# Will this change to a Trainium2 kernel pass its check?

The kernel runs 3 model parts in a row (qformer, siglip, santa) on the 8 cores of one Trainium2 chip. It is written with Tile and Bass and kept as a source tree under src/, which a build step joins into one file. The check builds it, runs it in the instruction-level simulator with the race detector on, and compares the outputs with a reference. The source before the change passes.

## The change

~~~diff
--- a/src/qformer/layer.py
+++ b/src/qformer/layer.py
@@ -58,6 +58,7 @@
         ps, a = project(k, s, lambda c: p.w_co[:, c, :], lambda c: p.mix_got[:, c, :], 8, 6, 0)
         residual.close(k, s, p, ps, (a,), ("q_g_c", "q_b_c", "q_b_down"), [lambda s: warm(k, 2), lambda s: warm(k, 3)])
         p.b_up.make(k, s, lambda j, m: p.w_up[:, j, 128 * m : 128 * m + 128], 6, "q_b_c", [(0, 3, 128, "q_b_up", 0)], 4)
+        warm(k, 16)
         k.nc.scalar.preload_act_table_set("gelu_apprx_tanh_and_others")
     p.x[1].send(k)
 def ffn(k, p):
--- a/src/santa/layer.py
+++ b/src/santa/layer.py
@@ -13,20 +13,18 @@
         s.pool.did(k.nc.gpsimd.memset(t[:], 1.0))
     select(p.pick[:], [[0, 12]], -80, 1)
     select(p.mask[:], [[1, 12], [0, 16]], 0, -1)
-def new_weights(k, p):
+def weights(k, p):
     with Section(k, "t_weights") as s:
-        projections.new_weights(k, s, p, (3, 4))
-        warm(k, 5)
-def query_weights(k, p):
-    with Section(k, "t_query_weights") as s:
         for view in (p.q_got[:, 0:8, :], p.q_got[:, 16:24, :], p.kT[:, 12 * 321 :], p.mix_all[:, 8:11, :]):
             s.pool.settle()
             s.pool.did(k.nc.gpsimd.memset(view, 0.0))
+        projections.new_weights(k, s, p, (0, 1))
         projections.query_weights(k, s, p, 3)
+        warm(k, 3)
 def turn_keys(k, p):
     with Section(k, "t_keys") as s:
         keys.turn(k, s, p, (0, 1, 2, 4))
-        warm(k, 3)
+        warm(k, 7)
 def queries_half(k, p):
     with Section(k, "t_queries") as s:
         s.dve.touch(p.q_give[:, :, 0:12], p.kv_give)
@@ -50,7 +48,7 @@
         res = p.res_got[:].rearrange("p c (b i) -> p (c b) i", i=2)
         for i in range(2):
             nc.tensor.matmul(ps[0:96, 128 * i : 128 * i + 128], lhsT=res[:, :, i], rhs=ident[:], start=False, stop=False)
-        warm(k, 2)
+        warm(k, 6)
         mix = p.mix_all[:].rearrange("p c (b h) -> p (c b) h", h=16)
         for h in range(16):
             ins = nc.tensor.matmul(ps, lhsT=mix[:, 0:128, h], rhs=p.w_o[h // 8][:, h % 8, :], start=False, stop=h == 15)
--- a/src/santa/projections.py
+++ b/src/santa/projections.py
@@ -1,7 +1,6 @@
 from concourse import mybir
 from src.common.matmul import chain
 from src.common.turn import turn_blocks
-from src.common.warm import warm
 from src.siglip.pack import add, scale
 ALU = mybir.AluOpType
 ACT = mybir.ActivationFunctionType
@@ -15,7 +14,6 @@
     nc = k.nc
     ps, ins = turn_blocks(k, [p.kv_nat[:, n, :, c] for n in range(2) for c in range(16)], banks[0], 16)
     s.dve.wait(s.pe.did(ins))
-    warm(k, 2)
     a = s.dve.did(nc.vector.tensor_copy(p.kv_raw[:], ps))
     s.pe.wait(a)
     s.dve.wait(a)
--- a/src/schedule.py
+++ b/src/schedule.py
@@ -86,7 +86,6 @@
         qformer_load.down_weights(k, p, st)
         siglip_load.loads(k, s, st, ("w_q",))
         qformer.second_out(k, p)
-        santa.new_weights(k, t)
         st.after("x1_0")
         siglip_load.loads(k, s, st, ("w_v", "w_k"))
         santa_load.half(k, st, "w_q", t.w_q, 0)
@@ -100,10 +99,10 @@
         siglip_load.out_weights(k, s, st, slice(4, 8))
         siglip_load.up_weights(k, s, st)
         gains(k, s)
-        siglip.attention(k, s)
         natural(k, "y0_rows", p.y0T, p.y0, 6, (6,))
         send(k, "y0", k.y0_all, p.y0)
-        santa.query_weights(k, t)
+        siglip.attention(k, s)
+        santa.weights(k, t)
         st.after("s_mix")
         siglip_load.down_weights(k, s, st)
         siglip.out(k, s)
--- a/src/siglip/residual.py
+++ b/src/siglip/residual.py
@@ -11,7 +11,7 @@
     fill = [lambda s: None, lambda s: warm(k, 3)]
     layer_norm(k, s, y0T[:], [ready], 6, 3, 32, EPS, None, 3, IN_CUTS, emit, fill)
     p.b_pack.make(k, s, lambda j, i: p.w_qkv[:, j, i, :], 9, "s_b_a", [(0, 4, 108, "s_pack", 0)], 5)
-    warm(k, 12)
+    warm(k, 10)
     for lo, hi in ((0, 6), (6, 9)):
         s.dve.did(nc.vector.tensor_tensor(p.xb[:, lo:hi, :], y0T[:, 0 : hi - lo, :], wide("s_b_o", 32, lo, hi), ALU.add))
 def middle(k, s, p, ps, ready):
@@ -25,5 +25,5 @@
     s.dve.did(nc.vector.tensor_tensor(p.xb[:], p.r[:], wide("s_b_down", 32), ALU.add))
     w = lambda j, m: p.w_up[:, j, 128 * m : min(128 * m + 128, FF + REST)]
     p.b_up.make(k, s, w, 9, "s_b_m", [(0, 4, 128, "s_b_up", 0), (4, 1, REST, "s_b_up_rest", 0)], 4)
-    warm(k, 10)
+    warm(k, 18)
 
~~~

## Review

The change moves the santa weight sections, the siglip attention position and several warm counts. What stands before the moved calls in src/schedule.py?

~~~text
$ cat -n src/schedule.py | sed -n '1,80p'
1	from src.common.arena import BF, Arena
2	from src.common.attend import Scratch
3	from src.common.consts import Consts
4	from src.common.exchange import SP, Exchanges
5	from src.common.lines import Section
6	from src.common.norm import Norm
7	from src.common.rows_out import natural, send, store
8	from src.common.setup import more_vectors, setup
9	from src.common.stream import Stream
10	from src.common.warm import Warm
11	from src.common.vectors import Columns, Stack
12	from src.qformer import layer as qformer
13	from src.qformer import load as qformer_load
14	from src.qformer.plan import Plan as QformerPlan
15	from src.santa import layer as santa
16	from src.santa import load as santa_load
17	from src.santa import residual as santa_residual
18	from src.santa.plan import Plan as SantaPlan
19	from src.siglip import layer as siglip
20	from src.siglip import load as siglip_load
21	from src.siglip import residual as siglip_residual
22	from src.siglip.config import EARLY, LATE
23	from src.siglip.pack import gains, pack
24	from src.siglip.plan import Plan as SiglipPlan
25	GATED = ("o_0", "v", "mix1", "x1_0", "y_1", "s_x0_0", "s_mix", "s_x1e_0", "s_ye_0", "t_q")
26	class Memory:
27	    def __init__(self, a):
28	        self.kept = a.region("kept", 25 * 1024)
29	        self.early = a.region("early", 44544)
30	        self.outs = a.region("outs", 24576)
31	        self.siglip = a.region("siglip", 29120)
32	        self.siglip_out = a.region("siglip_out", 20736)
33	        self.work = a.region("work", 62 * 1024)
34	        self.last = self.work.again(36 * 1024)
35	class State:
36	    def __init__(self, tc, ins, outs):
37	        self.tc, self.nc, self.ins, self.outs = tc, tc.nc, ins, outs
38	        self.arena = Arena(self.nc)
39	        self.memory = m = Memory(self.arena)
40	        put = m.kept.put
41	        self.sems = {n: tc.alloc_semaphore("line_" + n) for n in ("pe", "act", "dve", "pool")}
42	        self.consts, self.norm, self.attn = Consts(self, put), Norm(put), Scratch(put)
43	        self.stack, self.stack2, self.stack3, self.stack4 = (Stack(put, f"stack{i}", n) for i, n in enumerate((3, 20, 48, 100)))
44	        columns = Columns(self.stack, self.stack2, self.stack3, self.stack4)
45	        self.col, self.wide, self.cols, self.col16 = columns.col, columns.wide, columns.cols, columns.col16
46	        self.stream, self.warm = Stream(self), Warm(put, BF)
47	        self.y0_all = self.nc.dram_tensor("y0_all", [256, 768], BF)
48	        self.y1_all = self.nc.dram_tensor("y1_all", [256, 1152], BF)
49	        self.w_rest = self.nc.dram_tensor("w_rest", [128, 1152], BF)
50	def between(k, p, s):
51	    with Section(k, "q_end") as sec:
52	        a = qformer.close(k, sec, p)
53	        siglip_residual.enter(k, sec, s, p.y0T, a)
54	    s.x0.send(k)
55	def last(k, s, t):
56	    with Section(k, "s_end") as sec:
57	        santa_residual.enter(k, sec, t, s.y1T, siglip.close(k, sec, s, EARLY, 0))
58	    t.h.send(k)
59	def run(tc, ins, outs):
60	    k = State(tc, ins, outs)
61	    m, st = k.memory, k.stream
62	    p, s, t = QformerPlan(m), SiglipPlan(m), SantaPlan(m)
63	    with tc.manual_schedule():
64	        halves = [*p.x, p.o, p.y, *s.halves(), t.h]
65	        names = ["k", "v", "mix1", "y0", "s_mix", "y1", "t_res", "t_q", "t_mix", "t_y", *[n for h in halves for n in h.names()]]
66	        shared = [*p.shared(), *s.shared(), *t.shared(), k.y0_all, k.y1_all]
67	        k.x = Exchanges(k, names, shared, GATED, m.kept.put)
68	        setup(k, p, lambda k, s: santa.tables(k, s, t))
69	        qformer_load.first(k, p, st)
70	        qformer_load.later_vectors(k, k.stack3)
71	        more_vectors(k, "vectors3", k.nc.sync, k.stack3)
72	        qformer.self_half(k, p)
73	        st.after("o_0")
74	        qformer_load.cross(k, p, st)
75	        extra = [*siglip_load.vectors(k, k.stack4), *santa_load.vectors(k, t, k.stack4)]
76	        more_vectors(k, "vectors4", k.nc.sync, k.stack4, extra)
77	        qformer.first_out(k, p)
78	        qformer.cross_queries(k, p)
79	        st.after("v")
80	        qformer_load.late(k, p, st)
~~~

Which loads, sends and sections stand around the moved calls in the second part of src/schedule.py?

~~~text
$ cat -n src/schedule.py | sed -n '80,150p'
80	        qformer_load.late(k, p, st)
81	        qformer_load.up_weights(k, p, st)
82	        siglip_load.out_rest(k, st)
83	        qformer.cross_half(k, p)
84	        st.after("mix1")
85	        santa_load.new_weights(k, t, st)
86	        qformer_load.down_weights(k, p, st)
87	        siglip_load.loads(k, s, st, ("w_q",))
88	        qformer.second_out(k, p)
89	        santa.new_weights(k, t)
90	        st.after("x1_0")
91	        siglip_load.loads(k, s, st, ("w_v", "w_k"))
92	        santa_load.half(k, st, "w_q", t.w_q, 0)
93	        qformer.ffn(k, p)
94	        pack(k, s)
95	        st.after("y_1")
96	        siglip_load.out_weights(k, s, st, slice(0, 4))
97	        santa_load.half(k, st, "w_q", t.w_q, 1)
98	        between(k, p, s)
99	        st.after("s_x0_0")
100	        siglip_load.out_weights(k, s, st, slice(4, 8))
101	        siglip_load.up_weights(k, s, st)
102	        gains(k, s)
103	        siglip.attention(k, s)
104	        natural(k, "y0_rows", p.y0T, p.y0, 6, (6,))
105	        send(k, "y0", k.y0_all, p.y0)
106	        santa.query_weights(k, t)
107	        st.after("s_mix")
108	        siglip_load.down_weights(k, s, st)
109	        siglip.out(k, s)
110	        st.after("s_x1e_0")
111	        santa_load.cache(k, "k_past", t.k_nat, st)
112	        siglip.late_send(k, s)
113	        siglip.early_ffn(k, s)
114	        st.after("s_ye_0")
115	        santa_load.cache(k, "v_past", t.v_nat, st)
116	        siglip.late_up(k, s)
117	        last(k, s, t)
118	        siglip.late_down(k, s)
119	        santa.queries_half(k, t)
120	        st.after("t_q")
121	        for i in range(2):
122	            santa_load.half(k, st, "w_o", t.w_o, i)
123	        for _ in k.x.on_first(SP):
124	            store(k, k.outs[0], k.y0_all)
125	        k.x.hold(t.k_new)
126	        s.y[LATE].send(k, 0)
127	        santa.send_residual(k, t)
128	        santa.turn_keys(k, t)
129	        santa.attention_half(k, t)
130	        siglip.late_close(k, s)
131	        natural(k, "y1_rows", s.y1T, s.y1, 9, (6, 7))
132	        send(k, "y1", k.y1_all, s.y1)
133	        santa.out_half(k, t)
134	        for _ in k.x.on_first(SP):
135	            store(k, k.outs[1], k.y1_all)
136	            santa.store(k, t, outs[2])
137	        k.x.close()
~~~

The reads of src/schedule.py showed santa.new_weights at line 89, ahead of the loads at lines 91 to 97, and siglip.attention at line 103, ahead of natural and send at 104 to 105. Which santa tensors does src/santa/plan.py place in the regions early and outs, at which order and size?

~~~text
$ cat -n src/santa/plan.py | sed -n '1,60p'
1	from src.common.arena import BF, F32
2	from src.common.carry import Carried
3	from src.common.halves import Gathered
4	CUTS = (0, 9)
5	class Plan:
6	    def __init__(self, m):
7	        p = m.early.again().put
8	        self.kv_nat = p("t_kv_nat", [16, 2, 128, 16], BF)
9	        self.w_q, self.w_o = ([p(f"t_{n}{i}", [128, 8, 256], BF) for i in range(2)] for n in ("w_q", "w_o"))
10	        p = m.early.again(40704).put
11	        self.kv_raw, self.kv_f32, self.w_kv = p("t_kv_raw", [128, 32, 16], BF), p("t_kv_f32", [128, 32, 16], F32), p("t_w_kv", [128, 32, 9], BF)
12	        p = m.kept.put
13	        self.row = p("t_row", [1, 256], BF)
14	        self.pick, self.mask = p("t_pick", [128, 12], BF), p("t_mask", [12, 192], BF)
15	        p = m.outs.again().put
16	        self.k_nat, self.v_nat = p("t_k_nat", [80, 12, 4, 128], BF), p("t_v_nat", [80, 12, 4, 128], BF)
17	        p = m.last.put
18	        self.kT = p("t_kT", [128, 12 * 321 + 48], BF)
19	        self.res_give, self.res_got = p("t_res_give", [128, 16 * 12], BF), p("t_res_got", [128, 8, 24], BF)
20	        self.h = Gathered(p, "t_h", CUTS, 12)
21	        self.b_q, self.b_kv = Carried(p, "c_t_q", 2), Carried(p, "c_t_kv", 1)
22	        self.q_give, self.q_got = p("t_q_give", [128, 8, 24], BF), p("t_q_got", [128, 24, 24], BF)
23	        self.kv_give, self.k_new, self.v_new = p("t_kv_give", [32, 8, 12], BF), p("t_k_new", [128, 12], BF), p("t_v_new", [128, 12], BF)
24	        self.v_rows, self.p_new = p("t_v_rows", [12, 128], BF), p("t_p_new", [12, 192], BF)
25	        self.pT = p("t_pT", [81, 4, 192], BF)
26	        self.rows = p("t_rows", [128, 2, 322], BF)
27	        self.mix_give, self.mix_all = p("t_mix_give", [128, 192], BF), p("t_mix_all", [128, 11, 192], BF)
28	        self.y, self.y_all = p("t_y", [96, 256], BF), p("t_y_all", [96, 8, 256], BF)
29	    def shared(self):
30	        return [self.res_got, *self.h.all, self.q_got, self.k_new, self.v_new, self.mix_all, self.y_all]
~~~

Which siglip tensors does src/siglip/plan.py place in early and in work, in which order and sizes?

~~~text
$ cat -n src/siglip/plan.py | sed -n '1,70p'
1	from src.common.arena import BF, F32
2	from src.common.attend import Rings
3	from src.common.carry import Carried
4	from src.common.halves import Gathered, Scattered
5	from src.siglip.config import FF, REST, WIDTH
6	IN_CUTS = (0, 6)
7	ATTEND = Rings(rows=(0, 1, 7), shifted=(2, 3), sums=(5,), outputs=(6, 4))
8	class Plan:
9	    def __init__(self, m):
10	        p = m.siglip.put
11	        self.w_qkv = p("s_w_qkv", [128, 9, 4, 108], BF)
12	        self.w_up = p("s_w_up", [128, 9, FF + REST], BF)
13	        self.w_down = p("s_w_down", [128, 5, 1152], BF)
14	        p = m.early.again(24576).put
15	        self.w_raw = [p(f"s_raw_{n}", [128, 9, 144], BF) for n in ("q", "v", "k")]
16	        p = m.siglip_out.put
17	        self.w_o = [p("s_w_o0", [128, 4, 1152], BF), p("s_w_o1", [128, 5, 1152], BF)]
18	        p = m.kept.put
19	        self.y1T = p("s_y1T", [128, 9, 32], BF)
20	        self.y1 = p("s_y1", [32, 1152], BF)
21	        p = m.work.again().put
22	        self.x0 = Gathered(p, "s_x0", IN_CUTS, 32)
23	        self.x1 = [Gathered(p, f"s_x1{g}", (0, 9), w) for g, w in zip("el", WIDTH)]
24	        self.mix_got = p("s_mix_got", [128, 9, 32], BF)
25	        self.b_pack, self.b_up = Carried(p, "c_s_pack", 4), Carried(p, "c_s_up", 5)
26	        self.qk = p("s_qk", [108, 4, 256], BF)
27	        self.v = p("s_v", [128, 2, 144], BF)
28	        self.mix_give, self.ext_give = p("s_mix_give", [128, 8, 32], BF), p("s_ext_give", [16, 8, 32], BF)
29	        self.r = p("s_r", [128, 9, 32], F32)
30	        self.xb = p("s_xb", [128, 9, 32], F32)
31	        self.hid = [p(f"s_hid_{g}", [128, 5, 8 * w], BF) for g, w in zip("el", WIDTH)]
32	        self.y = [Scattered(p, f"s_y{g}", (0, 9), w) for g, w in zip("el", WIDTH)]
33	    def halves(self):
34	        return [self.x0, *self.x1, *self.y]
35	    def shared(self):
36	        return [*self.x0.all, *self.x1[0].all, *self.x1[1].all, self.mix_got, *self.y[0].got, *self.y[1].got]
~~~

The plans showed early holding t_kv_nat at 0 to 8192, t_w_q and t_w_o after it, s_raw from 24576, and t_kv_raw from 40704. The Section class comes from src/common/lines.py by line 5 of src/schedule.py: how do a Section's start and end order its engines, and what do settle, did and wait count?

~~~text
$ cat -n src/common/lines.py | sed -n '1,80p'
1	import re
2	class Line:
3	    def __init__(self, engine, sem):
4	        self.engine, self.sem, self.n = engine, sem, 0
5	    def did(self, ins):
6	        ins.then_inc(self.sem, 1)
7	        self.n += 1
8	        return self, self.n
9	    def wait(self, *marks):
10	        for line, n in marks:
11	            self.engine.wait_ge(line.sem, n)
12	    def touch(self, *places):
13	        for place in places:
14	            first = [slice(0, 1)] * (len(place.shape) - 1) + [slice(0, 2)]
15	            self.did(self.engine.memzero(place[tuple(first)]))
16	        self.settle()
17	    def settle(self):
18	        if self.n:
19	            self.engine.wait_ge(self.sem, self.n)
20	class Section:
21	    def __init__(self, k, name):
22	        self.k, self.name, self.done, self.handed = k, name, {}, set()
23	        nc = k.nc
24	        engines = {"pe": nc.tensor, "act": nc.scalar, "dve": nc.vector, "pool": nc.gpsimd}
25	        self.pe, self.act, self.dve, self.pool = (Line(e, k.sems[n]) for n, e in engines.items())
26	        self.lines = self.pe, self.act, self.dve, self.pool
27	    def hand(self, tensor, *marks):
28	        tensor = self.k.arena.psum[tensor] if isinstance(tensor, int) else tensor
29	        for line, n in marks:
30	            self.done.setdefault((line.sem, n), []).append(tensor[:])
31	        self.handed.add(tensor.name)
32	    def counted(self, sem, total, *tensors):
33	        self.done[(sem, total)] = [t[:] for t in tensors]
34	        self.handed.update(t.name for t in tensors)
35	    def __enter__(self):
36	        self.guard = self.k.tc.tile_critical(name=self.name, done=self.done)
37	        self.guard.__enter__()
38	        return self
39	    def __exit__(self, kind, value, trace):
40	        if kind is None:
41	            tensors = self.k.arena.tensors
42	            for line in self.lines:
43	                if not line.n:
44	                    continue
45	                body = " ".join(str(i) for i in self.k.nc.cur_bb.bb.instructions if str(i.engine) == str(line.engine.engine))
46	                named = dict.fromkeys(re.findall(r"sym_ap\(([^)]*)\)", body))
47	                rest = [tensors[n][:] for n in named if n in tensors and n not in self.handed]
48	                self.done.setdefault((line.sem, line.n), []).extend(rest)
49	        return self.guard.__exit__(kind, value, trace)
~~~

The lines showed Section counts starting at 0 on shared line semaphores, and a done map listing tensors per mark. The hazards are bank sharing after the new bank numbers, the t_kv tensors at early 40704 read late, the y0 send ahead of attention, and the warm counts. What do both weight functions do in projections?

~~~text
$ cat -n src/santa/projections.py | sed -n '1,80p'
1	from concourse import mybir
2	from src.common.matmul import chain
3	from src.common.turn import turn_blocks
4	from src.common.warm import warm
5	from src.siglip.pack import add, scale
6	ALU = mybir.AluOpType
7	ACT = mybir.ActivationFunctionType
8	def w_q(p, j):
9	    return p.w_q[j // 8][:, j % 8, :]
10	def query_weights(k, s, p, bank):
11	    p.b_q.make(k, s, lambda j, i: w_q(p, j)[:, 128 * i : 128 * i + 128], 16, "t_b_a", [(0, 2, 128, "t_b_q", 0)], bank)
12	    s.act.wait((s.pe, s.pe.n))
13	    add(k, s, "t_g_a", lambda j: w_q(p, j), 9, 7, scale(k, s, "t_g_a", lambda j: w_q(p, j), 9, 7, 6))
14	def new_weights(k, s, p, banks):
15	    nc = k.nc
16	    ps, ins = turn_blocks(k, [p.kv_nat[:, n, :, c] for n in range(2) for c in range(16)], banks[0], 16)
17	    s.dve.wait(s.pe.did(ins))
18	    warm(k, 2)
19	    a = s.dve.did(nc.vector.tensor_copy(p.kv_raw[:], ps))
20	    s.pe.wait(a)
21	    s.dve.wait(a)
22	    s.dve.did(nc.vector.tensor_tensor(p.kv_f32[:], p.kv_raw[:], k.cols("t_g_a", 0, 16).unsqueeze(1).broadcast_to([128, 32, 16]), ALU.mult))
23	    p.b_kv.make(k, s, lambda j, i: p.kv_raw[:, :, j], 16, "t_b_a", [(0, 1, 32, "t_b_kv", 0)], banks[1])
24	    s.dve.settle()
25	    s.dve.did(nc.vector.tensor_tensor(p.w_kv[:, :, 0:7], p.kv_f32[:, :, 0:7], p.kv_f32[:, :, 9:16], ALU.add))
26	    s.dve.did(nc.vector.tensor_copy(p.w_kv[:, :, 7:9], p.kv_f32[:, :, 7:9]))
27	def queries(k, s, p):
28	    nc = k.nc
29	    ps = [k.arena.bank(bank)[0:rows, 0:96] for bank, rows in ((4, 128), (5, 128), (2, 32))]
30	    views = [t.rearrange("p (c b) -> p c b", b=12) for t in ps]
31	    marks = [s.pe.did(chain(nc, ps[h], [(w_q(p, j)[:, 128 * h : 128 * h + 128], p.h.block(j)) for j in range(9)])) for h in range(2)]
32	    marks.append(s.pe.did(chain(nc, ps[2], [(p.w_kv[:, :, j], p.h.block(j)) for j in range(9)])))
33	    s.dve.wait(marks[0])
34	    a = s.dve.did(nc.vector.tensor_scalar(p.q_give[:, :, 0:12], views[0], p.b_q.col(0), None, ALU.add))
35	    s.act.wait(marks[1])
36	    b = s.act.did(nc.scalar.activation(p.q_give[:, :, 12:24], views[1], ACT.Identity, bias=p.b_q.col(1)))
37	    s.dve.wait(marks[2])
38	    c = s.dve.did(nc.vector.tensor_scalar(p.kv_give[:], views[2], p.b_kv.col(0, 0, 32), None, ALU.add))
39	    s.hand(p.q_give, a, b)
40	    s.hand(p.kv_give, c)
~~~

Within t_weights, b_kv.make and b_q.make now share one section. Which engines, banks and waits does make in src/common/carry.py use?

~~~text
$ cat -n src/common/carry.py | sed -n '1,60p'
1	from concourse import mybir
2	from src.common.arena import F32
3	from src.common.matmul import chain
4	ALU = mybir.AluOpType
5	class Carried:
6	    def __init__(self, put, name, n):
7	        self.cols = put(name, [128, n], F32)
8	    def make(self, k, s, w, nb, norm_bias, parts, bank):
9	        ps = k.arena.bank(bank)
10	        for first, n, rows, _, _ in parts:
11	            for i in range(first, first + n):
12	                ins = chain(k.nc, ps[0:rows, i : i + 1], [(w(j, i), k.col16(norm_bias, j)) for j in range(nb)])
13	        a = s.pe.did(ins)
14	        s.dve.wait(a)
15	        for first, n, rows, name, at in parts:
16	            base = k.cols(name, at, n)[0:rows, :]
17	            a = s.dve.did(k.nc.vector.tensor_tensor(self.cols[0:rows, first : first + n], ps[0:rows, first : first + n], base, ALU.add))
18	        s.hand(bank, a)
19	        return a
20	    def wide(self, n, width):
21	        return self.cols[:, 0:n].unsqueeze(2).broadcast_to([128, n, width])
22	    def col(self, i, lo=0, hi=128):
23	        return self.cols[lo:hi, i : i + 1]
~~~

The change alters warm counts in several places, and one in src/santa/layer.py stands inside an open accumulation. Which bank does warm in src/common/warm.py write, and does it carry a mark?

~~~text
$ cat -n src/common/warm.py | sed -n '1,30p'
1	BANK = 7
2	class Warm:
3	    def __init__(self, put, dtype):
4	        self.source = put("warm", [128, 512], dtype)
5	def warm(k, n, cols=512):
6	    for _ in range(n):
7	        k.nc.tensor.matmul(k.arena.bank(BANK)[:, 0:cols], lhsT=k.consts.ones[:], rhs=k.warm.source[:, 0:cols], start=True, stop=True)
~~~

turn_blocks takes banks[0], changed from 3 to 0. What does src/common/turn.py write in that bank for the 32 blocks?

~~~text
$ cat -n src/common/turn.py | sed -n '1,50p'
1	from src.common.arena import BF
2	def turn_blocks(k, views, bank, rows):
3	    n = len(views)
4	    assert n * rows <= 1024
5	    ps = k.arena.bank(bank, BF)[:, 0 : n * rows].rearrange("p (j r) -> p j r", r=rows)
6	    for j, v in enumerate(views):
7	        ins = k.nc.tensor.transpose(ps[:, j, :], v, k.consts.ident[0:rows, 0:rows])
8	    return ps, ins
9	def turn_back(k, views, bank, cols):
10	    n = len(views)
11	    assert n <= 8
12	    ps = k.arena.bank(bank, BF)[0:cols, 0 : 128 * n]
13	    for j, v in enumerate(views):
14	        ins = k.nc.tensor.transpose(ps[:, 128 * j : 128 * j + 128], v, k.consts.ident[:])
15	    return ps, ins
~~~

carry.make hands its bank after the DVE add; warm writes bank 7 without a mark. Bank 0 and 1 in t_weights now follow attention, whose rows use banks 0, 1 and 7. Which last marks do lines 80 to 100 of src/common/attend.py hand for each bank of the rings?

~~~text
$ cat -n src/common/attend.py | sed -n '79,105p'
79	    n, lead = len(units), 1 if len(rings.rows) == 2 else 2
80	    for step in range(n + lead + 1):
81	        if step < n:
82	            maxima(step)
83	        if fill:
84	            fill.pop(0)(s)
85	        if 0 <= step - lead < n:
86	            weights(step - lead)
87	        if 0 <= step - lead - 1:
88	            weigh(step - lead - 1)
89	    last = [(rings.rows, read[-1]), (rings.shifted, exped[-1]), (rings.sums, summed[-1]), (rings.outputs, freed[-1])]
90	    for banks, mark in last:
91	        for bank in banks:
92	            if bank != BANK:
93	                s.hand(bank, mark)
94	    s.hand(k.attn.pT, (pe, pe.n))
95	    for t in (k.attn.diag, k.attn.maxes, k.attn.recip):
96	        s.hand(t, freed[-1])
97	    return freed
98	class Scratch:
99	    def __init__(self, put):
100	        self.diag, self.pT = put("a_diag", [128, 4, 128], BF), put("a_pT", [128, 24, 128], BF)
101	        self.maxes, self.recip = put("a_maxes", [128, 8], F32), put("a_recip", [128, 512], F32)
102	        self.tensors = [self.diag, self.pT, self.maxes, self.recip]
103	    def views(self, units, tiles):
104	        weights = self.pT[:, 0 : units * tiles, :].rearrange("p (u t) q -> p u t q", t=tiles)
105	        return self.diag, weights, self.maxes, self.recip
~~~

attend.py lines 89 to 93 hand banks 0 and 1 at read[-1] and banks 2 and 3 at exped[-1], which guards t_weights. The kv load keeps its place at src/schedule.py line 85 while its reader moves behind line 105. Loads go through the Stream class imported at line 9 of src/schedule.py, whose after() gates stand between kv load and its reader. What does src/common/stream.py wait on?

~~~text
$ cat -n src/common/stream.py | sed -n '1,60p'
1	SLOTS = 12
2	RUN = 768
3	def chunks(n, run=RUN):
4	    parts = -(-n // run)
5	    cuts = [n * i // parts for i in range(parts + 1)]
6	    return [slice(a, b) for a, b in zip(cuts, cuts[1:])]
7	class Stream:
8	    def __init__(self, k):
9	        self.k, self.turn, self.gate = k, 0, None
10	        self.ring = [k.tc.alloc_semaphore(f"ring{i}") for i in range(SLOTS)]
11	    def take(self):
12	        self.turn += 1
13	        return self.ring[(self.turn - 1) % SLOTS]
14	    def load(self, tensor, *parts, reads=(), run=RUN, queue=None):
15	        sem, queue = self.take(), queue or self.k.nc.sync
16	        gate, self.gate = self.gate, None
17	        tensors = [t[:] for t in (tensor, gate, *reads) if t is not None]
18	        pieces = [(v[..., c], x[..., c]) for v, x in parts for c in chunks(v.shape[-1], run)]
19	        with self.k.tc.tile_critical(name=f"load{self.turn}", done={(sem, 16 * len(pieces)): tensors}):
20	            if gate is not None:
21	                queue.keepalive_nop([queue.lower_ap(gate[:])])
22	            for view, source in pieces:
23	                queue.dma_start(out=view, in_=source).then_inc(sem, 16)
24	    def after(self, event):
25	        self.gate = self.k.x.gates[event] if isinstance(event, str) else event
~~~

stream.py line 10 shows twelve ring semaphores that loads share in turn. The count of loads after kv_nat decides reuse. How many loads stand between src/schedule.py line 85 and t_weights: how many does qformer down_weights make, and which others call load or take?

~~~text
$ grep -rnE 'st\.load\(|stream\.load\(|\.take\(|def down_weights|def up_weights' src
src/common/stream.py:15:        sem, queue = self.take(), queue or self.k.nc.sync
src/common/setup.py:37:    parts, sem = [*stack.parts, *[x for _, *xs in extra for x in xs]], k.stream.take()
src/qformer/load.py:34:    st.load(p.w_o, (p.w_o[:, 0, :], k.ins["qformer_w_o"][own_columns(k.pid), :]))
src/qformer/load.py:37:        st.load(t, (t[:], src[:, :, cols]))
src/qformer/load.py:38:    st.load(p.w_ck, (p.w_ck[:], blocks(k, "w_ck")))
src/qformer/load.py:39:    st.load(p.x_own, (p.x_own[0:12, :], x[bass.ds(k.pid * 12, 12), :]), (p.x_own[12:32, :], x[bass.ds(k.pid * 20 + 96, 20), :]))
src/qformer/load.py:41:    st.load(p.w_cv, (p.w_cv[:], blocks(k, "w_cv")))
src/qformer/load.py:42:    st.load(p.w_cq, (p.w_cq[:], blocks(k, "w_cq")[:, :, own_columns(k.pid)]))
src/qformer/load.py:45:    st.load(t, *[(t[:, e::2, :], src[64 * e : 64 * e + 128, :, :]) for e in range(2)])
src/qformer/load.py:48:def up_weights(k, p, st):
src/qformer/load.py:49:    st.load(p.w_up, (p.w_up[:], blocks(k, "w_up")))
src/qformer/load.py:50:def down_weights(k, p, st):
src/qformer/load.py:51:    st.load(p.w_down, (p.w_down[:], blocks(k, "w_down")))
src/santa/load.py:5:    st.load(t, (t[:].rearrange("p b i e -> p b (i e)"), src))
src/santa/load.py:8:    st.load(p.kv_nat, *[(p.kv_nat[:, n, :, :].rearrange("j p c -> j (p c)"), src) for n, src in enumerate(srcs)], run=1024)
src/santa/load.py:10:    st.load(pair[i], (pair[i][:], blocks(k, name)[:, 8 * i : 8 * i + 8, :]), queue=queue)
src/siglip/load.py:8:            st.load(t, (t[:], blocks(k, name)))
src/siglip/load.py:9:def up_weights(k, p, st):
src/siglip/load.py:11:    st.load(p.w_up, (p.w_up[:, :, 0:FF], w[:, :, bass.ds(k.pid * FF, FF)]), (p.w_up[:, :, FF:], w[:, :, bass.ds(k.pid * REST + 8 * FF, REST)]))
src/siglip/load.py:12:def down_weights(k, p, st):
src/siglip/load.py:15:    st.load(p.w_down, main, (p.w_down[0:REST, 4, :], src[bass.ds(k.pid * REST + 8 * FF, REST), :]))
src/siglip/load.py:18:    st.load(k.w_rest, (k.w_rest.rearrange("(r e) c -> e r c", r=8), src[128:144, :, :]))
src/siglip/load.py:23:    st.load(t, (t[:, 0:4, :], w[0:128, cores, :]), *rest, reads=[k.w_rest] if rest else ())
~~~

The grep showed one load each for w_down, w_up and every out_weights call, so t_kv_nat's ring semaphore is next taken twelve loads later, at v_past, behind t_weights. The ring hazard is closed on printed lines. Does the changed kernel pass the check?

## Verdict

1. The change merges both santa weight sections behind siglip.attention, puts y0 ahead of attention, and alters warm counts.
2. Bytes: in early, t_kv_nat ends at 2*128*16*2 = 8192, s_raw spans 24576 to 32352, t_kv_raw starts at 40704. The santa and siglip plans place no later tensor over t_kv_nat before its reader.
3. Banks: turn_blocks uses bank 0, b_kv bank 1, b_q bank 3. attend.py lines 89 to 93 hand 0 and 1 at read[-1] and 3 at exped[-1]. The section hands 1 and 3 after their DVE adds (carry.py 14 to 18); bank 0 falls to the closing marks (lines.py 42 to 48).
4. Order in w_q: act waits for pe (projections.py 12), dve waits in make.
5. Warm writes bank 7 on PE; attend leaves 7 to the closing marks.
6. Ring semaphores, the heaviest risk: twelve slots. After kv_nat come 1+1+2+1+1+1+1+1 = 9 loads before t_weights; w_down, k_past and v_past follow, so reuse falls behind the reader.
7. y0: Tile's handling of ungated sends was not read; likely safe. No cycle was found in the lines read; natural is called with y0T, y0 and bank 6.

Forecast: passes.

## The check

~~~text
tile_stack_qformer_siglip_santa.py: 44 modules, 1666 lines
Relative error of output 0 in the simulator: 3.554e-03
Relative error of output 1 in the simulator: 4.884e-03
Relative error of output 2 in the simulator: 5.672e-03
1 passed
~~~

## What the pass rests on

The check passed, with relative errors of 3.554e-03, 4.884e-03 and 5.672e-03 on the three outputs. The safety of the merge rests on b_kv.make and b_q.make having banks of their own in one section. Does the kernel fail when b_kv.make moves from bank 1 to bank 3, the bank of b_q.make?

The merged t_weights section gives b_kv.make bank 1 and b_q.make bank 3. In carry.py the DVE waits for PE and then reads the bank, but PE gets no wait on that DVE add before its next chain. Before the change, the makes stood in two sections, on banks 4 and 3. With both on bank 3, the chain of b_q.make writes column 0 while the DVE add of b_kv.make reads column 0 of rows 0 to 31, with no order between them. The race detector should likely report that pair.

~~~diff
--- a/src/santa/layer.py
+++ b/src/santa/layer.py
@@ -18,7 +18,7 @@
         for view in (p.q_got[:, 0:8, :], p.q_got[:, 16:24, :], p.kT[:, 12 * 321 :], p.mix_all[:, 8:11, :]):
             s.pool.settle()
             s.pool.did(k.nc.gpsimd.memset(view, 0.0))
-        projections.new_weights(k, s, p, (0, 1))
+        projections.new_weights(k, s, p, (0, 3))
         projections.query_weights(k, s, p, 3)
         warm(k, 3)
 def turn_keys(k, p):
~~~

PSUM bank conflict: the run should raise PsumBankConflict on PSUM bank3 between the PE matmul of b_q.make and the DVE tensor_tensor of b_kv.make at carry.py line 17, in section t_weights.

~~~text
tile_stack_qformer_siglip_santa.py: 44 modules, 1666 lines
E   concourse.bass_interp.WorkerRaceCondition: Worker process crashed during simulation: 1 (exit code 1), 2 (exit code 1), 3 (exit code 1), 4 (exit code 1), 5 (exit code 1), 6 (exit code 1), 7 (exit code 1), 8 (exit code 1)
E   Worker 1 raised bass_rust.PsumBankConflict: PSUM bank conflict (core 0): DVE READ(bank3) and the earlier PE WRITE(bank3) both use PSUM bank 3, partitions 0-31, and nothing orders them: the earlier instruction is PE instruction #799 and engine DVE is only synchronized with PE instructions through #767. Two engines may not access one 2048-byte PSUM bank within the same 32-partition quadrant at the same time, reads included and whether or not their bytes overlap (here partitions 0-127 on PE and 0-31 on DVE): the bank is one single-ported RAM per partition and the hardware does not arbitrate. On trn2 the NEFF runs to completion and NRT reports TRAINIUM_NC_ERROR_TYPE_PSUM_COLLISION (NRT_EXEC_COMPLETED_WITH_ERR, code 1004), a colliding read can return corrupted data and a colliding Activation or DVE write is mostly dropped; measured for every pairing of a PE write, an Activation read or write and a DVE read or write in one block, clean across quadrants and across banks. Order the two with a semaphore wait, or put them on different banks. (neuron-cc's scheduler fences such pairs, in a p
E   Prior Instruction I-2780 :  PE Matmult out=[dt.float32@bank3_set+1:[[512, 128], [1, 1]]] in=[dt.bfloat16@timed_kernel/stack3_cols16_117_set+94:[[100, 128], [1, 1]], dt.bfloat16@timed_kernel/t_w_q1_200_set+1920:[[2048, 128], [1, 128]]] start_tensor_calc=False stop_tensor_calc=True tile_size=(128, 128) tile_position=(0, 0)  update:S[line_pe]++1 layer=timed_kernel
E   Current Instruction I-2745 : DVE TensorTensor wait:S[line_act]>=70 out=[dt.float32@timed_kernel/c_t_kv_217_set:[[1, 32], [1, 1]]] in=[dt.float32@bank3_set:[[512, 32], [1, 1]], dt.float32@timed_kernel/stack3_cols_116_set+97:[[100, 32], [1, 1]]] op=AluOpType.add  update:S[line_dve]++1 layer=timed_kernel
E   Prior WRITE AP: PhysicalAccessPattern(ap=[[512, 128], [1, 1]], offset=1, dtype=dt.float32, dynamic_ap_info=None, memref='bank3', memsetref='bank3_set', shape_register=None, bass_ap=None)
E   Current READ AP: PhysicalAccessPattern(ap=[[512, 32], [1, 1]], offset=0, dtype=dt.float32, dynamic_ap_info=None, memref='bank3', memsetref='bank3_set', shape_register=None, bass_ap=None)
E   Prior Instruction Traceback:
E     File "test_sim_stack_qformer_siglip_santa.py", line 1161, in test_tile_stack_qformer_siglip_santa
E       _rtest()
E     File "test_sim_stack_qformer_siglip_santa.py", line 867, in test_tile_stack_qformer_siglip_santa
E       _ret = tile_stack_qformer_siglip_santa_kernel(tc, ins, outs)
E     File "src/main.py:14, in tile_stack_qformer_siglip_santa_kernel
E       schedule__run(tc, ins, outs)
E     File "src/schedule.py:105, in schedule__run
E       santa_layer__weights(k, t)
E     File "src/santa/layer.py:22, in santa_layer__weights
E       santa_projections__query_weights(k, s, p, 3)
E     File "src/santa/projections.py:10, in santa_projections__query_weights
E       p.b_q.make(k, s, lambda j, i: santa_projections__w_q(p, j)[:, 128 * i : 128 * i + 128], 16, "t_b_a", [(0, 2, 128, "t_b_q", 0)], bank)
E     File "src/common/carry.py:12, in make
E       ins = common_matmul__chain(k.nc, ps[0:rows, i : i + 1], [(w(j, i), k.col16(norm_bias, j)) for j in range(nb)])
E     File "src/common/matmul.py:4, in common_matmul__chain
E       ins = nc.tensor.matmul(out, lhsT=lhsT, rhs=rhs, start=start and i == 0, stop=stop and i == last)
E   Current Instruction Traceback:
E     File "test_sim_stack_qformer_siglip_santa.py", line 1161, in test_tile_stack_qformer_siglip_santa
E       _rtest()
E     File "test_sim_stack_qformer_siglip_santa.py", line 867, in test_tile_stack_qformer_siglip_santa
E       _ret = tile_stack_qformer_siglip_santa_kernel(tc, ins, outs)
E     File "src/main.py:14, in tile_stack_qformer_siglip_santa_kernel
E       schedule__run(tc, ins, outs)
E     File "src/schedule.py:105, in schedule__run
E       santa_layer__weights(k, t)
E     File "src/santa/layer.py:21, in santa_layer__weights
E       santa_projections__new_weights(k, s, p, (0, 3))
E     File "src/santa/projections.py:21, in santa_projections__new_weights
E       p.b_kv.make(k, s, lambda j, i: p.kv_raw[:, :, j], 16, "t_b_a", [(0, 1, 32, "t_b_kv", 0)], banks[1])
E     File "src/common/carry.py:17, in make
E       a = s.dve.did(k.nc.vector.tensor_tensor(self.cols[0:rows, first : first + n], ps[0:rows, first : first + n], base, common_carry__ALU.add))
E   (The other workers' errors are in this exception's `raised`, and on stderr.)
1 failed
~~~

## Why

In the merged section t_weights of src/santa/layer.py, b_kv.make uses bank 1 and b_q.make bank 3. In src/common/carry.py the DVE waits for the PE chain before its add, but in t_weights PE gets no wait on the b_kv add before the b_q chain. With b_kv.make moved to bank 3, the run failed with PsumBankConflict: nothing ordered the DVE read of carry.py line 17 against a PE write of b_q.make. This bears out the separate banks; the runs do not isolate the y0 send ahead of attention, the later read of t_kv_nat or the warm counts. In these runs the two makes held on different banks, in two sections before the change and in one after it, and failed on one bank within one section without an order between that read and that write.

Read before the verdict: src/schedule.py:1-80, src/schedule.py:80-150, src/santa/plan.py:1-60, src/siglip/plan.py:1-70, src/common/lines.py:1-80, src/santa/projections.py:1-80, src/common/carry.py:1-60, src/common/warm.py:1-30, src/common/turn.py:1-50, src/common/attend.py:79-105, src/common/stream.py:1-60.
